# Will this change to a Trainium2 kernel pass its check?

The kernel runs 3 model parts in a row (swinl, fnetl, tinyllama) on the 8 cores of one Trainium2 chip. It is written with Tile and Bass and kept as a source tree under src/, which a build step joins into one file. The check builds it, runs it in the instruction-level simulator with the race detector on, and compares the outputs with a reference. The source before the change passes.

## The change

~~~diff
--- a/src/schedule.py
+++ b/src/schedule.py
@@ -90,16 +90,17 @@
     mlp.down(k, "c", (0, 2, 4), (k.dve, k.act))
     for i in range(3):
         mlp.send(k, "c", i)
-    mlp.up(k, "d", (6, 7, 0))
+    mlp.up(k, "d", (6, 7, 2))
     k.dve.wait(k.at["y0_zero"])
     mlp.finish(k, "c", 0, ((64, 128),))
     k.stream.until("w_gate0", k.at["xg1_sent"])
     fourier.residual(k)
     mlp.down(k, "d", (6, 2), (k.act, k.act))
-    warm(k, 6, 5, hot)
     fourier.positions(k, 0, 5, k.dve)
     fourier.positions(k, 1, 6, k.act)
     ln_mid.send(k, "e", k.at["xg1"])
+    for i in range(3):
+        mlp.send(k, "d", i)
     fourier.channels(k)
     first_norm.run(k)
     warm(k, 4, 7, hot)
@@ -116,6 +117,9 @@
     mlp.down(k, "e", (6, 2), (k.act, k.act))
     for a in range(2):
         rows.transpose(k, a, "x1g0", (2, 3))
+    for i in range(2):
+        mlp.send(k, "e", i, k.at["red2_2"])
+    mlp.finish(k, "d", 6, ((32, 64), (64, 80)), k.at["y0_read"])
     mlp2.add_parts(k, (2,), (0, 1))
     warm(k, 6, 7, hot)
     k.at["y1c_own"] = mlp2.second_norm(k, t["y1c"][:], 1)
@@ -125,20 +129,15 @@
     for a in range(2):
         mlp2.down(k, a, 0, (6, 2)[a], (k.act, k.act))
         mlp2.send(k, a, k.at["y1c_1"])
-    for batch, n in (("d", 3), ("e", 2)):
-        for i in range(n):
-            mlp.send(k, batch, i)
     k.stream.until("w_dn3_3", *(k.at[f"rede{i}_sent"] for i in range(2)))
     inputs.gain(k)
-    warm(k, 4, 7, hot)
     inputs.transposed(k)
     warm(k, 3, 6, hot)
     inputs.scale(k)
-    gate_up.matmuls(k, 0, {})
+    gate_up.matmuls(k, 0, {3: lambda: rest_rows(k)})
     gate_up.silu(k, 0)
     parts = lambda: mlp2.add_parts(k, (0, 1), (6, 7))
-    rows_d = lambda: mlp.finish(k, "d", 6, ((32, 64), (64, 80)), k.at["y0_read"])
-    gate_up.matmuls(k, 1, {1: parts, 4: lambda: rest_norm(k), 6: rows_d, 9: lambda: rest_rows(k), 12: lambda: gate_up.transpose(k, 0)})
+    gate_up.matmuls(k, 1, {1: parts, 5: lambda: rest_norm(k), 9: lambda: gate_up.transpose(k, 0)})
     gate_up.silu(k, 1)
     down.first_half(k)
     gate_up.transpose(k, 1)
~~~

## Review

The diff moves mlp.send for batches "d" and "e" earlier, changes mlp.up's banks for "d" from (6, 7, 0) to (6, 7, 2), and moves mlp.finish of "d" and rest_rows. Which calls surround these hunks in src/schedule.py, and what stands between the moved calls and their old places?

~~~text
$ cat -n src/schedule.py | sed -n '72,150p'
72	    mix.transpose(k, 2, 5)
73	    oproj.add(k, 1)
74	    oproj.add(k, 2)
75	    ln_in.more_columns(k)
76	    tables.spread(k, (2, 3, 5, 6))
77	    k.pe.wait(k.at["w_up1"])
78	    hot = t["w_up1"][:].rearrange("p k c -> p (k c)")[:, :512]
79	    warm(k, 4, 7, hot)
80	    ln_mid.normalize(k)
81	    ln_mid.transposed(k)
82	    ln_mid.send(k, "c")
83	    consts.pairs(k)
84	    fnetl_loads.bias_row(k, k.at["x1_1"])
85	    ln_mid.send(k, "d", k.at["h2cg"])
86	    k.stream.until("sin_d1", k.at["h2cg"])
87	    tables.transpose(k)
88	    warm(k, 15, 1, hot)
89	    mlp.up(k, "c", (4, 5, 6))
90	    mlp.down(k, "c", (0, 2, 4), (k.dve, k.act))
91	    for i in range(3):
92	        mlp.send(k, "c", i)
93	    mlp.up(k, "d", (6, 7, 0))
94	    k.dve.wait(k.at["y0_zero"])
95	    mlp.finish(k, "c", 0, ((64, 128),))
96	    k.stream.until("w_gate0", k.at["xg1_sent"])
97	    fourier.residual(k)
98	    mlp.down(k, "d", (6, 2), (k.act, k.act))
99	    warm(k, 6, 5, hot)
100	    fourier.positions(k, 0, 5, k.dve)
101	    fourier.positions(k, 1, 6, k.act)
102	    ln_mid.send(k, "e", k.at["xg1"])
103	    fourier.channels(k)
104	    first_norm.run(k)
105	    warm(k, 4, 7, hot)
106	    mlp.up(k, "e", (6, 7, 0))
107	    first_norm.send(k, 2, 1)
108	    k.stream.until("w_gate2", k.at["x1g2_1_sent"])
109	    warm(k, 6, 7, hot)
110	    rows.transpose(k, 2, "x1g2", (2, 3))
111	    first_norm.send(k, 0, 2, k.at["x1g2_1"])
112	    warm(k, 3, 7, hot)
113	    mlp2.up(k, 2, 3, (0, 1, 6, 5))
114	    mlp2.down(k, 2, 2, 4, (k.dve, k.act))
115	    k.stream.until("w_up33", k.at["red2_2_sent"])
116	    mlp.down(k, "e", (6, 2), (k.act, k.act))
117	    for a in range(2):
118	        rows.transpose(k, a, "x1g0", (2, 3))
119	    mlp2.add_parts(k, (2,), (0, 1))
120	    warm(k, 6, 7, hot)
121	    k.at["y1c_own"] = mlp2.second_norm(k, t["y1c"][:], 1)
122	    rows.send(k, "y1c", t["y1g"], t["y1c"], 2, 1, k.at["y1c_own"])
123	    k.stream.until("w_dn3_2", k.at["y1c_1_sent"], k.at["xT1_1"], *(k.at[f"redc{i}_sent"] for i in range(3)))
124	    mlp2.up(k, 0, 2, (6, 7))
125	    for a in range(2):
126	        mlp2.down(k, a, 0, (6, 2)[a], (k.act, k.act))
127	        mlp2.send(k, a, k.at["y1c_1"])
128	    for batch, n in (("d", 3), ("e", 2)):
129	        for i in range(n):
130	            mlp.send(k, batch, i)
131	    k.stream.until("w_dn3_3", *(k.at[f"rede{i}_sent"] for i in range(2)))
132	    inputs.gain(k)
133	    warm(k, 4, 7, hot)
134	    inputs.transposed(k)
135	    warm(k, 3, 6, hot)
136	    inputs.scale(k)
137	    gate_up.matmuls(k, 0, {})
138	    gate_up.silu(k, 0)
139	    parts = lambda: mlp2.add_parts(k, (0, 1), (6, 7))
140	    rows_d = lambda: mlp.finish(k, "d", 6, ((32, 64), (64, 80)), k.at["y0_read"])
141	    gate_up.matmuls(k, 1, {1: parts, 4: lambda: rest_norm(k), 6: rows_d, 9: lambda: rest_rows(k), 12: lambda: gate_up.transpose(k, 0)})
142	    gate_up.silu(k, 1)
143	    down.first_half(k)
144	    gate_up.transpose(k, 1)
145	    down.second_half(k)
146	    down.finish(k)
147	def rest_rows(k):
148	    mlp.finish(k, "e", 6, ((0, 32),), k.at["y0_read"])
149	    mlp.send_rest(k, k.at["y0d1"], k.at["y0e1"])
150	def rest_norm(k):
~~~

The lines show "d" and "e" sends stood at src/schedule.py:128-130, after line 123, with finish of "d" inside gate_up.matmuls at line 141. From the mlp calls in the diff: src/swinl/mlp.py, likely the module's file, is to show which tiles, semaphores and engines up, down, send, finish and send_rest use, and which waits they carry.

~~~text
$ cat -n src/swinl/mlp.py | sed -n '1,80p'
1	from src.common.gather import to_rank0
2	from src.common.lanes import copy
3	from src.common.types import ACT, OP
4	from src.swinl.config import BATCHES, HIDDEN_TILES
5	from src.swinl.ln_in import col
6	def up(k, batch, banks):
7	    nc, t = k.nc, k.t
8	    lo, hi = BATCHES[batch]
9	    blocks, arrivals = hi - lo, k.at[f"h2{batch}g"]
10	    w = t["w_up1"][:].rearrange("p k (c m) -> p k m c", m=HIDDEN_TILES)
11	    k.pe.wait(k.at["w_up1"])
12	    step = 6 // len(arrivals)
13	    outs, last = [], {}
14	    for i, arrived in enumerate(arrivals):
15	        for m in range(HIDDEN_TILES):
16	            if i == 0:
17	                k.take(banks[m])
18	                outs.append(k.arena.bank(banks[m])[:, : 128 * blocks])
19	            k.pe.wait(arrived)
20	            for kt in range(step * i, step * i + step):
21	                last[m] = nc.tensor.matmul(outs[m], lhsT=w[:, kt, m, :], rhs=t[f"h2{batch}g"][:, :, kt, :], start=kt == 0, stop=kt == 5)
22	            if i == len(arrivals) - 1:
23	                gelu(k, batch, m, outs[m], k.pe.mark(last[m]), banks[m])
24	def gelu(k, batch, m, out, ready, bank):
25	    blocks = BATCHES[batch][1] - BATCHES[batch][0]
26	    k.act.wait(ready)
27	    dst = k.t["hid" + batch][:, m].rearrange("p a (r b) -> p r a b", b=16)
28	    src = out.rearrange("p (r a b) -> p r a b", a=blocks, b=16)
29	    k.at[f"hid{batch}{m}"] = k.act.mark(k.nc.scalar.activation(dst, src, ACT.Gelu_apprx_tanh, bias=col(k, "b_up", m)))
30	    k.give([k.at[f"hid{batch}{m}"]], bank)
31	def down(k, batch, banks, lanes):
32	    nc, t = k.nc, k.t
33	    k.pe.wait(k.at["w_dn1"], *(k.at[f"hid{batch}{m}"] for m in range(HIDDEN_TILES)))
34	    lo, hi = BATCHES[batch]
35	    for i in range(hi - lo):
36	        done, b0 = [], banks[i % len(banks)]
37	        k.take(b0, b0 + 1)
38	        for n, lane in enumerate(lanes):
39	            out = k.arena.bank(b0 + n)[:, :384]
40	            for m in range(HIDDEN_TILES):
41	                inst = nc.tensor.matmul(out, lhsT=t["hid" + batch][:, m, i, :], rhs=t["w_dn1"][:, m, 384 * n : 384 * n + 384], start=m == 0, stop=m == 2)
42	            lane.wait(k.pe.mark(inst))
43	            done.append(copy(k, lane, t["part" + batch][:, i, 384 * n : 384 * n + 384], out))
44	            k.give([done[n]], b0 + n)
45	        k.at[f"part{batch}{i}"] = done
46	def send(k, batch, i, *after):
47	    dst, src = (k.t[name + batch][:, i, :] for name in ("red", "part"))
48	    k.exchange.send(f"red{batch}{i}", dst, src, k.at[f"part{batch}{i}"], *after, rearrange="R (S b) f -> S (R b) f")
49	def finish(k, batch, b0, rows, *after):
50	    nc, t = k.nc, k.t
51	    lo, hi = BATCHES[batch]
52	    k.take(b0, b0 + 1)
53	    for n in range(2):
54	        c, out = slice(384 * n, 384 * n + 384), k.arena.bank(b0 + n)[:, :384]
55	        nc.tensor.matmul(out, lhsT=t["ones"][:], rhs=t["b_dn1"][:, c], start=True, stop=False)
56	        for g in range(lo, hi):
57	            k.pe.wait(k.at[f"red{batch}{g - lo}"])
58	            at = 128 - 16 * g
59	            inst = nc.tensor.matmul(out, lhsT=t["wsel"][:, at : at + 128], rhs=t["red" + batch][:, g - lo, c], start=False, stop=g == hi - 1)
60	        k.dve.wait(k.pe.mark(inst), k.at["x1s1"], *after)
61	        for r0, r1 in rows:
62	            done = k.dve.mark(nc.vector.tensor_tensor(out=t["y0"][r0:r1, c], in0=out[r0:r1, :], in1=t["x1"][r0:r1, c], op=OP.add))
63	        k.give([done], b0 + n)
64	        k.at[f"y0{batch}{n}"] = done
65	        if batch == "c":
66	            k.exchange.send(f"xg{n}", t["xg"][:, :, c], t["y0"][80:128, c], done, repeat="R (a b) f -> S (R b) a f", sizes={"a": 3})
67	def send_rest(k, *after):
68	    rows = lambda r: [(k.t["y0ng"][16 * r : 16 * r + 16, g, :], k.t["y0"][16 * g : 16 * g + 16, :]) for g in range(5)]
69	    to_rank0(k, "y0ng", rows, *after)
~~~

src/swinl/mlp.py lines 16-30 and 37-44 bracket PSUM use in k.take and k.give; send goes through k.exchange (line 48), finish waits y0_read and x1s1 on k.dve (line 60). From those names: where are take, give, exchange, y0_read, y0_zero and x1s1 defined or set in src?

~~~text
$ grep -rnE 'def (take|give|mark|send|until|matmuls|to_rank0|wait|bank|warm)\b|exchange = |y0_read|y0_zero|x1s1|\by0d1|\by0e1|red2_2\b|BATCHES =|_sent"\]' src
src/swinl/ln_mid.py:16:    k.act.wait(m, k.at["x1s1"])
src/swinl/ln_mid.py:42:def send(k, batch, *after):
src/swinl/config.py:5:BATCHES = {"c": (5, 8), "d": (2, 5), "e": (0, 2)}
src/swinl/mlp.py:46:def send(k, batch, i, *after):
src/swinl/mlp.py:60:        k.dve.wait(k.pe.mark(inst), k.at["x1s1"], *after)
src/schedule.py:63:    k.at["y0_zero"] = k.pool.mark(nc.gpsimd.memset(t["y0"][:], 0.0))
src/schedule.py:67:    k.stream.until("sin_d0", k.at["mix_got2_sent"])
src/schedule.py:94:    k.dve.wait(k.at["y0_zero"])
src/schedule.py:96:    k.stream.until("w_gate0", k.at["xg1_sent"])
src/schedule.py:108:    k.stream.until("w_gate2", k.at["x1g2_1_sent"])
src/schedule.py:115:    k.stream.until("w_up33", k.at["red2_2_sent"])
src/schedule.py:123:    k.stream.until("w_dn3_2", k.at["y1c_1_sent"], k.at["xT1_1"], *(k.at[f"redc{i}_sent"] for i in range(3)))
src/schedule.py:131:    k.stream.until("w_dn3_3", *(k.at[f"rede{i}_sent"] for i in range(2)))
src/schedule.py:140:    rows_d = lambda: mlp.finish(k, "d", 6, ((32, 64), (64, 80)), k.at["y0_read"])
src/schedule.py:148:    mlp.finish(k, "e", 6, ((0, 32),), k.at["y0_read"])
src/schedule.py:149:    mlp.send_rest(k, k.at["y0d1"], k.at["y0e1"])
src/common/warm.py:1:def warm(k, n, bank, data, width=512):
src/common/arena.py:35:    def bank(self, b, n=1, dtype=F32):
src/common/stream.py:18:    def until(self, last, *after):
src/common/lanes.py:4:    def mark(self, inst):
src/common/lanes.py:8:    def wait(self, *marks):
src/common/exchange.py:4:    def send(self, name, dst, src, *after, **form):
src/common/exchange.py:11:        k.at[name + "_sent"] = sent, k.nc.gpsimd.remote_dma_broadcast_local_sem_inc
src/common/exchange.py:12:        k.sent.append(k.at[name + "_sent"])
src/common/gather.py:7:def to_rank0(k, name, pieces, *after):
src/common/kernel.py:14:        self.stream, self.exchange = Stream(self), Exchange(self)
src/common/kernel.py:19:    def take(self, *banks):
src/common/kernel.py:22:    def give(self, marks, *banks):
src/tinyllama/gate_up.py:5:def matmuls(k, c, between):
src/fnetl/mlp.py:38:def send(k, a, *after):
src/fnetl/rows.py:4:def send(k, name, dst, src, a, blocks, *after):
src/fnetl/first_norm.py:13:def send(k, a, blocks, *after):
src/fnetl/fourier.py:23:    k.at["y0_read"] = k.pe.mark(inst)
~~~

The grep shows take and give at src/common/kernel.py:19 and :22, exchange at :14, y0_read set at src/fnetl/fourier.py:23, y0_zero at src/schedule.py:63; the lines show no x1s1 or red2_2 assignment. Following take and give: what do they record, does a bank owner hold waits for the next taker, and which engine waits?

~~~text
$ cat -n src/common/kernel.py | sed -n '1,45p'
1	from src.common.arena import Arena
2	from src.common.exchange import Exchange
3	from src.common.lanes import Lane
4	from src.common.stream import Side, Stream
5	class Kernel:
6	    def __init__(self, tc, ins):
7	        self.tc, self.nc, self.ins = tc, tc.nc, ins
8	        nc = tc.nc
9	        self.pe, self.act, self.dve = Lane(tc, nc.tensor, "pe"), Lane(tc, nc.scalar, "act"), Lane(tc, nc.vector, "dve")
10	        self.pool, self.sp = Lane(tc, nc.gpsimd, "pool"), Lane(tc, nc.sync, "sp")
11	        self.arena = Arena(nc)
12	        self.t, self.at, self.sent = {}, {}, []
13	        self.bank_free = {b: () for b in range(8)}
14	        self.stream, self.exchange = Stream(self), Exchange(self)
15	        self.act_side, self.pool_side, self.sp_side = Side(self, self.act, "aside"), Side(self, self.pool, "pside"), Side(self, self.sp, "sside")
16	    def put(self, plan):
17	        for name, zone, offset, shape, dtype in plan:
18	            self.t[name] = self.arena.put(name, zone, offset, shape, dtype)
19	    def take(self, *banks):
20	        for b in banks:
21	            self.pe.wait(*self.bank_free[b])
22	    def give(self, marks, *banks):
23	        for b in banks:
24	            self.bank_free[b] = tuple(marks)
25	    def close(self, done, early):
26	        for sem, n in self.sent:
27	            self.pool.wait((sem, n))
28	        self.pool.mark(self.nc.gpsimd.memset(self.t["tiny"][:, 2:3], 0.0))
29	        early = dict(early)
30	        for name in list(early):
31	            for other in self.arena.aliases(name):
32	                early.setdefault(other, early[name])
33	        rest = [self.arena.psum[:]] + [t[:] for n, t in self.t.items() if n not in early]
34	        for lane in (self.pe, self.act, self.dve, self.pool):
35	            done[lane.sem, lane.n] = list(rest)
36	        for name, marks in early.items():
37	            for sem, n in marks:
38	                done.setdefault((sem, n), []).append(self.t[name][:])
~~~

From the earlier grep, src/common/exchange.py:4 defines send and lines 11-12 store the sent mark. Which engine issues the exchange, which marks does it wait for, and do the semaphores for each name come from one shared counter whose order the earlier "d" and "e" sends would change?

~~~text
$ cat -n src/common/exchange.py | sed -n '1,45p'
1	class Exchange:
2	    def __init__(self, k):
3	        self.k, self.n = k, 0
4	    def send(self, name, dst, src, *after, **form):
5	        k, tc = self.k, self.k.tc
6	        got, sent = tc.alloc_semaphore(f"got_{self.n}", fresh=True), tc.alloc_semaphore(f"sent_{self.n}")
7	        self.n += 1
8	        k.pool.wait(*after)
9	        i = k.nc.gpsimd.remote_dma_broadcast_einops(dst, src, remote_sem=got, local_sem=sent, **form)
10	        k.at[name] = got, i.ins.remote_sem_inc()
11	        k.at[name + "_sent"] = sent, k.nc.gpsimd.remote_dma_broadcast_local_sem_inc
12	        k.sent.append(k.at[name + "_sent"])
~~~

src/common/kernel.py:19-24 shows take makes the PE wait for the marks of the last give, and src/common/exchange.py:8 makes pool wait for the marks passed, with one fresh semaphore per name (line 6). The sends write remote redd and rede earlier. Following those destinations and y0ng from src/swinl/mlp.py:47 and :68: where are they placed, and what names are in those plans?

~~~text
$ grep -rnE '"(redd|rede|redc|y0ng|partd|parte|partc|red2|part2)|"red|"part|\.put\(' src
src/swinl/mlp.py:43:            done.append(copy(k, lane, t["part" + batch][:, i, 384 * n : 384 * n + 384], out))
src/swinl/mlp.py:45:        k.at[f"part{batch}{i}"] = done
src/swinl/mlp.py:47:    dst, src = (k.t[name + batch][:, i, :] for name in ("red", "part"))
src/swinl/mlp.py:48:    k.exchange.send(f"red{batch}{i}", dst, src, k.at[f"part{batch}{i}"], *after, rearrange="R (S b) f -> S (R b) f")
src/swinl/mlp.py:57:            k.pe.wait(k.at[f"red{batch}{g - lo}"])
src/swinl/mlp.py:59:            inst = nc.tensor.matmul(out, lhsT=t["wsel"][:, at : at + 128], rhs=t["red" + batch][:, g - lo, c], start=False, stop=g == hi - 1)
src/swinl/mlp.py:68:    rows = lambda r: [(k.t["y0ng"][16 * r : 16 * r + 16, g, :], k.t["y0"][16 * g : 16 * g + 16, :]) for g in range(5)]
src/swinl/mlp.py:69:    to_rank0(k, "y0ng", rows, *after)
src/swinl/plan.py:42:    ("partc", "w_l3", 51968, [128, 3, 768], BF16),
src/swinl/plan.py:43:    ("redc", "w_l3", 56576, [128, 3, 768], BF16),
src/swinl/plan.py:46:    ("parte", "w_l3", 65792, [128, 2, 768], BF16),
src/swinl/plan.py:49:    ("partd", "w_in", 6912, [128, 3, 768], BF16),
src/swinl/plan.py:50:    ("redd", "w_in", 11520, [128, 3, 768], BF16),
src/swinl/plan.py:51:    ("rede", "w_in", 16128, [128, 2, 768], BF16),
src/swinl/plan.py:53:    ("y0ng", "out", 0, [128, 5, 768], BF16),
src/schedule.py:19:        k.put(p)
src/schedule.py:23:        arrived = {"y0ng": ("y0ng", "y0ng_own"), "xg": ("xg0", "xg1"), "y1g": ("y1c_0", "y1c_1", "y1r", "y1r_own"), **{f"y2g{n}": (f"y2g_{n}",) for n in range(4)}}
src/schedule.py:31:        (y0[:640, :].rearrange("(g p) c -> p g c", p=128), t["y0ng"][:]),
src/schedule.py:115:    k.stream.until("w_up33", k.at["red2_2_sent"])
src/schedule.py:123:    k.stream.until("w_dn3_2", k.at["y1c_1_sent"], k.at["xT1_1"], *(k.at[f"redc{i}_sent"] for i in range(3)))
src/schedule.py:131:    k.stream.until("w_dn3_3", *(k.at[f"rede{i}_sent"] for i in range(2)))
src/common/kernel.py:18:            self.t[name] = self.arena.put(name, zone, offset, shape, dtype)
src/tinyllama/down.py:23:        done = lane.mark(nc.scalar.copy(t["part3"][:, c], bank) if n % 2 else nc.vector.tensor_copy(t["part3"][:, c], bank))
src/tinyllama/down.py:25:        k.exchange.send(f"red3_{n}", t["red3"][:, c], t["part3"][:, c], done, rearrange="R (S b) f -> S (R b) f")
src/tinyllama/down.py:35:        k.pe.wait(k.at[f"red3_{n}"])
src/tinyllama/down.py:37:        m = k.pe.mark(nc.tensor.matmul(y[rows, :], lhsT=t["wsel"][:, 128:160], rhs=t["red3"][:, 512 * n : 512 * n + 512], start=False, stop=True, skip_group_check=True))
src/tinyllama/plan.py:14:    ("part3", "w_dft", 28032, [128, 2048], BF16),
src/tinyllama/plan.py:15:    ("red3", "w_in", 0, [128, 2048], BF16),
src/fnetl/mlp.py:33:        done.append(copy(k, lane, t["part2"][:, a, 512 * n : 512 * n + 512], k.arena.bank(b0 + n)))
src/fnetl/mlp.py:35:    k.at[f"part2_{a}"] = done
src/fnetl/mlp.py:40:    k.exchange.send(f"red2_{a}", t["red2"][:, a, :], t["part2"][:, a, :], k.at[f"part2_{a}"], *after, rearrange="R (S b) f -> S (R b) f")
src/fnetl/mlp.py:50:        k.pe.wait(k.at[f"red2_{a}"])
src/fnetl/mlp.py:53:            inst = nc.tensor.matmul(v[64 * h : 64 * h + 64, :], lhsT=t["wsel"][:, at : at + 64], rhs=t["red2"][:, a, 512 * h : 512 * h + 512], start=False, stop=a == blocks[-1], skip_group_check=True)
src/fnetl/plan.py:28:    ("part2", "w_dft", 9216, [128, 3, 1024], BF16),
src/fnetl/plan.py:29:    ("red2", "out", 7680, [128, 3, 1024], BF16),
~~~

The grep places redd at w_in 11520 and rede at 16128, 4608 and 3072 bytes wide by their shapes, and partd at 6912, with parte in w_l3 at 65792. Earlier remote writes are safe only if these bytes hold no live tile. From those zone names: which tiles does every plan place in w_in and out?

~~~text
$ grep -rnE '"w_in"|"out",|"w_in|"w_l3", (6|7)[0-9]{4}' src
src/swinl/plan.py:3:    ("w_q", "w_in", 0, [128, 6, 384], BF16),
src/swinl/plan.py:4:    ("w_k", "w_in", 4608, [128, 6, 384], BF16),
src/swinl/plan.py:5:    ("w_v", "w_in", 9216, [128, 6, 384], BF16),
src/swinl/plan.py:6:    ("vtab", "w_in", 13824, [128, 3, 480], BF16),
src/swinl/plan.py:21:    ("xw", "w_in", 16704, [128, 2, 768], BF16),
src/swinl/plan.py:22:    ("p", "w_in", 19776, [128, 2, 4, 256], BF16),
src/swinl/plan.py:44:    ("h2eg", "w_l3", 61184, [128, 8, 6, 32], BF16),
src/swinl/plan.py:45:    ("hide", "w_l3", 64256, [128, 3, 2, 128], BF16),
src/swinl/plan.py:46:    ("parte", "w_l3", 65792, [128, 2, 768], BF16),
src/swinl/plan.py:47:    ("h2dg", "w_in", 0, [128, 8, 6, 48], BF16),
src/swinl/plan.py:48:    ("hidd", "w_in", 4608, [128, 3, 3, 128], BF16),
src/swinl/plan.py:49:    ("partd", "w_in", 6912, [128, 3, 768], BF16),
src/swinl/plan.py:50:    ("redd", "w_in", 11520, [128, 3, 768], BF16),
src/swinl/plan.py:51:    ("rede", "w_in", 16128, [128, 2, 768], BF16),
src/swinl/plan.py:53:    ("y0ng", "out", 0, [128, 5, 768], BF16),
src/common/arena.py:4:    "w_in": 24576,
src/tinyllama/plan.py:15:    ("red3", "w_in", 0, [128, 2048], BF16),
src/tinyllama/plan.py:16:    ("y2", "w_in", 21248, [128, 512], BF16),
src/tinyllama/plan.py:17:    ("square", "w_in", 22272, [128, 1024], BF16),
src/tinyllama/plan.py:18:    *((f"y2g{n}", "out", 19968 + 1024 * n, [128, 512], BF16) for n in range(4)),
src/fnetl/plan.py:24:    ("t1", "w_in", 19200, [128, 512], F32),
src/fnetl/plan.py:29:    ("red2", "out", 7680, [128, 3, 1024], BF16),
src/fnetl/plan.py:30:    ("y1g", "out", 13824, [128, 3, 1024], BF16),
~~~

The plans place w_v, vtab and xw under redd and rede, and nothing but y0ng at out 0. Hazards: a late reader of those three; y0 overwritten before its readers; banks 5, 6, 7 losing a wait through removed warm calls or the moved finish; pool stalled by red2_2. Where are these tiles read and banks taken?

~~~text
$ grep -rnE 'take\(|bank_free|t\["(xw|vtab|w_v|y0)"\]|"(xw|vtab|w_v)"|y0_own|warm\.py' src
src/swinl/mix.py:16:    k.take(bank)
src/swinl/ln_mid.py:27:        k.take(b)
src/swinl/mlp.py:17:                k.take(banks[m])
src/swinl/mlp.py:37:        k.take(b0, b0 + 1)
src/swinl/mlp.py:52:    k.take(b0, b0 + 1)
src/swinl/mlp.py:62:            done = k.dve.mark(nc.vector.tensor_tensor(out=t["y0"][r0:r1, c], in0=out[r0:r1, :], in1=t["x1"][r0:r1, c], op=OP.add))
src/swinl/mlp.py:66:            k.exchange.send(f"xg{n}", t["xg"][:, :, c], t["y0"][80:128, c], done, repeat="R (a b) f -> S (R b) a f", sizes={"a": 3})
src/swinl/mlp.py:68:    rows = lambda r: [(k.t["y0ng"][16 * r : 16 * r + 16, g, :], k.t["y0"][16 * g : 16 * g + 16, :]) for g in range(5)]
src/swinl/plan.py:5:    ("w_v", "w_in", 9216, [128, 6, 384], BF16),
src/swinl/plan.py:6:    ("vtab", "w_in", 13824, [128, 3, 480], BF16),
src/swinl/plan.py:21:    ("xw", "w_in", 16704, [128, 2, 768], BF16),
src/swinl/ln_in.py:23:    x, xn, ready = t["xw"], t["xn"], []
src/swinl/attention.py:9:    k.take(b0, b0 + 1)
src/swinl/attention.py:11:    k.pe.wait(k.at["flip"], *k.at[f"qk{m}"], k.at["vtab"])
src/swinl/attention.py:15:        v = t["vtab"][i : i + 32, m, :]
src/swinl/attention.py:44:        k.take(bank)
src/swinl/attention.py:60:        k.take(6 + m % 2)
src/swinl/loads.py:10:    out = [(f"x{i}", t["xw"][:, i, :], x[128 * i : 128 * i + 128, :]) for i in range(2)]
src/swinl/loads.py:12:    out += [("w_v", t["w_v"][:], runs(ins["swinl_w_v"])), ("w_o", t["w_o"][:], tiled(ins["swinl_w_o"]))]
src/swinl/loads.py:22:    k.at["vtab"] = k.act_side.load([(t["vtab"][32 * i : 32 * i + 32, :, :], table(i)) for i in range(4)])
src/swinl/qkv.py:14:    k.take(bank_q, bank_k)
src/swinl/qkv.py:33:    k.take(bank)
src/swinl/qkv.py:35:    k.pe.wait(k.at["w_v"], k.at["colb_in"], k.at["ones"])
src/swinl/qkv.py:38:        inst = nc.tensor.matmul(out, lhsT=t["hT"][:, kt, 128 * i : 128 * i + 128], rhs=t["w_v"][:, kt, :], start=False, stop=kt == 5)
src/swinl/oproj.py:3:    k.take(0, 1)
src/schedule.py:43:    k.stream.until("w_v")
src/schedule.py:61:    k.exchange.send("x_got", t["x_got"][:], t["xw"][:], k.at["x0"], k.at["x1"], k.at["w_v"], rearrange="R (S b) h f -> S (R b) h f")
src/schedule.py:63:    k.at["y0_zero"] = k.pool.mark(nc.gpsimd.memset(t["y0"][:], 0.0))
src/common/warm.py:2:    k.take(bank)
src/common/kernel.py:13:        self.bank_free = {b: () for b in range(8)}
src/common/kernel.py:19:    def take(self, *banks):
src/common/kernel.py:21:            self.pe.wait(*self.bank_free[b])
src/common/kernel.py:24:            self.bank_free[b] = tuple(marks)
src/tinyllama/down.py:11:    k.take(*BANKS)
src/tinyllama/down.py:28:    k.take(SUM)
src/tinyllama/inputs.py:14:        k.take(b)
src/tinyllama/gate_up.py:8:    k.take(*BANKS[c])
src/tinyllama/gate_up.py:30:    k.take(b)
src/fnetl/norm.py:6:    k.take(bank)
src/fnetl/tables.py:5:    k.take(7)
(48 lines in all)
~~~

The grep shows warm takes its bank itself (src/common/warm.py:2), as do qkv, attention and gate_up.py:8; w_v, vtab and xw readers lie in qkv.py, attention.py:15, ln_in.py:23 and the x_got send at schedule.py:61. From gate_up.matmuls in the diff: which banks does chunk 0 hold open while its key 3 runs rest_rows on banks 6 and 7?

~~~text
$ cat -n src/tinyllama/gate_up.py | sed -n '1,42p'
1	from src.common.types import ACT, BF16, OP
2	from src.tinyllama.config import CHUNKS
3	from src.tinyllama.inputs import ORDER
4	BANKS = ((0, 1), (4, 5))
5	def matmuls(k, c, between):
6	    nc, t = k.nc, k.t
7	    lo, hi = CHUNKS[c]
8	    k.take(*BANKS[c])
9	    for i, kt in enumerate(ORDER):
10	        k.pe.wait(k.at[f"hT3_{kt}"], k.at[f"w_gate{kt // 4}"], k.at[f"w_up3{kt // 4}"])
11	        for b, w in zip(BANKS[c], ("w_gate", "w_up3")):
12	            inst = nc.tensor.matmul(k.arena.bank(b)[:, : hi - lo], lhsT=t["hT3"][:, kt, :], rhs=t[w][:, kt, lo:hi], start=i == 0, stop=i == 15)
13	        if i in between:
14	            between[i]()
15	    k.at[f"gu{c}"] = k.pe.mark(inst)
16	def silu(k, c):
17	    nc, t = k.nc, k.t
18	    lo, hi = CHUNKS[c]
19	    g, u = (k.arena.bank(b)[:, : hi - lo] for b in BANKS[c])
20	    th, gated = t["th"][:, lo:hi], t["gated"][:, lo:hi]
21	    k.act.wait(k.at[f"gu{c}"], k.at["rms"])
22	    k.dve.wait(k.act.mark(nc.scalar.activation(th, g, ACT.Tanh, scale=t["ms"][:, 3:4])))
23	    k.dve.then(nc.vector.scalar_tensor_tensor(out=gated, in0=th, scalar=1.0, in1=g, op0=OP.add, op1=OP.mult))
24	    k.at[f"hid3_{c}"] = k.dve.mark(nc.vector.scalar_tensor_tensor(out=t["hid3"][:, lo:hi], in0=u, scalar=t["ms"][:, 4:5], in1=gated, op0=OP.mult, op1=OP.mult))
25	    k.give([k.at[f"hid3_{c}"]], *BANKS[c])
26	def transpose(k, c):
27	    nc, t = k.nc, k.t
28	    lo, hi = CHUNKS[c]
29	    b = 2 + c
30	    k.take(b)
31	    k.pe.wait(k.at[f"hid3_{c}"])
32	    pt = k.arena.bank(b, dtype=BF16)[:, :384].rearrange("p (k c) -> p k c", c=128)
33	    for j in range(3):
34	        at = lo + 128 * j
35	        w = min(128, hi - at)
36	        inst = nc.tensor.transpose(pt[:w, j, :], t["hid3"][:, at : at + w], t["ident"][:])
37	    k.act.wait(k.pe.mark(inst))
38	    if c == 0:
39	        done = k.act.mark(nc.scalar.copy(t["hidT3"][:, :3, :], pt))
40	    else:
41	        nc.scalar.copy(t["hidT3"][:, 3:5, :], pt[:, :2, :])
42	        done = k.act.mark(nc.scalar.copy(t["hidT3"][:64, 5, :], pt[:64, 2, :]))
~~~

gate_up.py:4 gives chunk 0 banks 0 and 1 and chunk 1 banks 4 and 5, so rest_rows on 6 and 7 touches neither open group. The move puts send_rest, hence to_rank0 for y0ng, before rest_norm. From src/common/gather.py:7: do the gathers share a semaphore, a branch or a wait whose order now changes?

~~~text
$ cat -n src/common/gather.py | sed -n '1,40p'
1	from concourse.libnrt import ArmIdentity
2	from concourse.replica_groups import CoreAddress, get_dma_mask_from_physical, logical_to_physical_core_id
3	def route(arm):
4	    phys = logical_to_physical_core_id(arm.logical - arm.logical % 8, arm.node_id_4)
5	    to = CoreAddress.from_physical(phys)
6	    return to.pnc, to.rid, get_dma_mask_from_physical(arm.pa.phys, phys)
7	def to_rank0(k, name, pieces, *after):
8	    got, sent = k.tc.alloc_semaphore(f"{name}_got", fresh=True), k.tc.alloc_semaphore(f"{name}_sent")
9	    n, g = len(pieces(0)), k.nc.gpsimd
10	    chip = [ArmIdentity(i, n=512) for i in range(8)]
11	    total = n * sum(route(arm)[2].bit_count() for arm in chip if arm.logical % 8)
12	    k.pool.wait(*after)
13	    for arm in g.switch_core_id():
14	        rank = arm.logical % 8
15	        engines = 0
16	        if rank:
17	            pid, rid, mask = route(arm)
18	            engines = mask.bit_count()
19	            for dst, src in pieces(rank):
20	                g.remote_dma(dst, src, remote_sem=got, local_sem=sent, pid=pid, routing_id=rid, dma_engine_mask=mask)
21	            g.sem_inc(got, total)
22	        if engines < 16:
23	            g.sem_inc(sent, n * (16 - engines))
24	    k.at[name] = got, total
25	    k.sent.append((sent, 16 * n))
26	    k.at[name + "_own"] = k.pool_side.load(pieces(0))
~~~

The move also puts the DVE write of y0 rows 32 to 80 earlier, guarded by y0_read, which the grep places at src/fnetl/fourier.py:23. Is that mark set after the final PE read of y0 or xg there, and which banks do positions, residual and channels take and give?

~~~text
$ cat -n src/fnetl/fourier.py | sed -n '1,60p'
1	from src.common.lanes import copy
2	def positions(k, n, bank, lane):
3	    nc, t = k.nc, k.t
4	    k.take(bank)
5	    k.pe.wait(k.at[f"xg{n}"], k.at["tT"])
6	    out = k.arena.bank(bank)[:, :384].rearrange("p (m c) -> p m c", c=128)
7	    for m in range(3):
8	        f = 3 * n + m
9	        for a in range(3):
10	            inst = nc.tensor.matmul(out[:, m, :], lhsT=t["xg"][:, a, 128 * f : 128 * f + 128], rhs=t["tT"][:, a].rearrange("p j c -> p (j c)"), start=a == 0, stop=a == 2)
11	    lane.wait(k.pe.mark(inst))
12	    k.at[f"pq{n}"] = copy(k, lane, t["pq"][:, 3 * n : 3 * n + 3].rearrange("p m j c -> p m (j c)"), out)
13	    k.give([k.at[f"pq{n}"]], bank)
14	def residual(k):
15	    nc, t = k.nc, k.t
16	    k.take(4)
17	    k.pe.wait(k.at["y0c1"])
18	    y = k.arena.bank(4)
19	    own, y0 = t["ident"][:, 80:128], t["y0"]
20	    nc.tensor.matmul(y[0:48, :], lhsT=own, rhs=y0[:, 0:512], start=True, stop=False, skip_group_check=True)
21	    nc.tensor.matmul(y[64:112, 0:256], lhsT=own, rhs=y0[:, 512:768], start=True, stop=False, skip_group_check=True)
22	    inst = nc.tensor.matmul(y[64:112, 256:512], lhsT=own, rhs=y0[:, 0:256], start=False, stop=False, skip_group_check=True)
23	    k.at["y0_read"] = k.pe.mark(inst)
24	def channels(k):
25	    nc, t = k.nc, k.t
26	    y = k.arena.bank(4)
27	    for j, name in enumerate(("cos_d", "sin_d")):
28	        for kt in range(8):
29	            k.pe.wait(k.at[f"{name}{kt // 4}"], k.at[f"pq{kt % 6 // 3}"])
30	            for h in range(2):
31	                inst = nc.tensor.matmul(
32	                    y[64 * h : 64 * h + 64, :],
33	                    lhsT=t["pq"][:, kt % 6, j, :],
34	                    rhs=t[name][:, kt, 512 * h : 512 * h + 512],
35	                    start=False,
36	                    stop=j == 1 and kt == 7,
37	                    skip_group_check=True,
38	                )
39	    k.at["fourier"] = k.pe.mark(inst)
~~~

gather.py:8 gives y0ng a fresh arrival semaphore and line 26 a load on pool_side; fourier.py:23 marks y0_read after the three y0 matmuls, and neither residual nor channels gives bank 4. Still open: do inputs.py and the fnetl users of banks 6 and 7 give them before the moved finishes, and do the loads on pool_side share a semaphore?

~~~text
$ grep -rnE 'give\(|pool_side|class Side|def load|alloc_semaphore|ORDER|take\(b\)|take\(\*banks|add_parts\(' src
src/swinl/mix.py:12:    k.give([k.at[f"mix{m}"]], 6 + m % 2)
src/swinl/mix.py:26:    k.give([k.at[f"mixT{m}"]], bank)
src/swinl/ln_mid.py:13:        k.give([k.at[f"x1s{n}"]], n)
src/swinl/ln_mid.py:27:        k.take(b)
src/swinl/ln_mid.py:40:    k.give([a], 2)
src/swinl/ln_mid.py:41:    k.give([b], 3)
src/swinl/mlp.py:30:    k.give([k.at[f"hid{batch}{m}"]], bank)
src/swinl/mlp.py:44:            k.give([done[n]], b0 + n)
src/swinl/mlp.py:63:        k.give([done], b0 + n)
src/swinl/ln_in.py:14:    k.give([k.at["cols_in"]], 2)
src/swinl/ln_in.py:48:    k.give([k.at["hT3"]], 0)
src/swinl/ln_in.py:49:    k.give([k.at["hT5"]], 1)
src/swinl/attention.py:39:    k.give([k.at[f"p{p}_1"]], b0, b0 + 1)
src/swinl/attention.py:55:    k.give([k.at[f"pT{p}"]], bank)
src/swinl/qkv.py:5:ORDER = (0, 4, 1, 2, 5, 3)
src/swinl/qkv.py:9:    for i, kt in enumerate(ORDER):
src/swinl/qkv.py:28:    k.give([dq], bank_q)
src/swinl/qkv.py:29:    k.give([dk], bank_k)
src/swinl/qkv.py:44:    k.give([k.at[f"v{i}"]], bank)
src/schedule.py:119:    mlp2.add_parts(k, (2,), (0, 1))
src/schedule.py:139:    parts = lambda: mlp2.add_parts(k, (0, 1), (6, 7))
src/common/stream.py:7:        self.ring = [k.tc.alloc_semaphore(f"load_{i}") for i in range(RING + HEAD)]
src/common/stream.py:33:class Side:
src/common/stream.py:36:    def load(self, parts, *after):
src/common/stream.py:37:        sem = self.k.tc.alloc_semaphore(f"{self.name}_{self.n}")
src/common/lanes.py:3:        self.e, self.sem, self.n, self.seen = engine, tc.alloc_semaphore(f"{name}_lane"), 0, {}
src/common/exchange.py:6:        got, sent = tc.alloc_semaphore(f"got_{self.n}", fresh=True), tc.alloc_semaphore(f"sent_{self.n}")
src/common/gather.py:8:    got, sent = k.tc.alloc_semaphore(f"{name}_got", fresh=True), k.tc.alloc_semaphore(f"{name}_sent")
src/common/gather.py:26:    k.at[name + "_own"] = k.pool_side.load(pieces(0))
src/common/kernel.py:15:        self.act_side, self.pool_side, self.sp_side = Side(self, self.act, "aside"), Side(self, self.pool, "pside"), Side(self, self.sp, "sside")
src/common/kernel.py:22:    def give(self, marks, *banks):
src/tinyllama/down.py:24:        k.give([done], BANKS[n])
src/tinyllama/inputs.py:4:ORDER = tuple(j for i in range(4) for j in (i, 4 + i, 8 + i, 12 + i))
src/tinyllama/inputs.py:14:        k.take(b)
src/tinyllama/inputs.py:29:        k.give([k.at[f"hT3_{kt}"]], b)
src/tinyllama/gate_up.py:3:from src.tinyllama.inputs import ORDER
src/tinyllama/gate_up.py:9:    for i, kt in enumerate(ORDER):
src/tinyllama/gate_up.py:25:    k.give([k.at[f"hid3_{c}"]], *BANKS[c])
src/tinyllama/gate_up.py:30:    k.take(b)
src/tinyllama/gate_up.py:44:    k.give([done], b)
(55 lines in all)
~~~

inputs.py:29 gives each bank with its hT3 mark, and stream.py:37 allocates a semaphore name per side load; the printed lines end before the fnetl gives, so that point stays open. Does the changed kernel pass the check?

## Verdict

1. The change sends "d" and "e" parts earlier, finishes them earlier, moves up "d" from bank 0 to bank 2 and drops two warm calls.
2. Remote bytes: redd is w_in 11520 to 16128 (11520 + 3*768*2), over w_v and vtab; rede is 16128 to 19200 (16128 + 2*768*2), over vtab and xw. p starts at 19776, t1 at 19200. The readers of w_v, vtab and xw printed (qkv.py:38, attention.py:15, ln_in.py:23, schedule.py:61) precede the h2 exchange, which mlp.py:19 waits for before the parts exist. Likely closed; the exchange's own waits were not read.
3. y0: finish waits for y0_read, marked after the y0 matmuls (fourier.py:20-23); xg sends rows 80 to 128, outside rows 0 to 80.
4. Banks: gate_up.py:4 holds 0, 1 and 4, 5; the finishes use 6 and 7. Down "e" at schedule.py:116 already takes 6 and 7 before finish "d". inputs.py:29 gives its banks. The fnetl gives before rest_rows were not printed: open, likely sound.
5. Semaphores: exchange.py:6 and gather.py:8 allocate fresh arrival semaphores; no count is shared there.
6. Blocking: the pool's wait for red2_2 follows its send, since schedule.py:115 already uses red2_2_sent. No wait on later work was seen.
7. The remote overwrite in step 2 weighs most; it comes out ordered, so the kernel likely passes.

Forecast: passes.

## The check

~~~text
tile_stack_swinl_fnetl_tinyllama.py: 38 modules, 1360 lines
Relative error of output 0 in the simulator: 4.185e-03
Relative error of output 1 in the simulator: 5.132e-03
Relative error of output 2 in the simulator: 6.487e-03
1 passed
~~~

## What the pass rests on

The check printed 1 passed, so no race was raised against the earlier sends on that run. The buffer choice that likely carries this is redd at w_in 11520, clear of h2dg at 0. From src/common/arena.py, where w_in is listed: does put refuse overlapping tiles, and how are the zone offsets formed?

~~~text
$ cat -n src/common/arena.py | sed -n '1,55p'
1	from src.common.types import F32
2	ZONES = {
3	    "const": 7680,
4	    "w_in": 24576,
5	    "w_o": 9216,
6	    "w_mlp1": 9216,
7	    "w_dft": 32768,
8	    "w_mlp2": 16384,
9	    "w_l3": 69632,
10	    "out": 25600,
11	    "x2": 17760,
12	}
13	class Arena:
14	    def __init__(self, nc):
15	        self.nc, at, self.base = nc, 0, {}
16	        total = sum(ZONES.values())
17	        self.slab = nc.alloc_sbuf_tensor("arena_slab", [128, total // 4], F32)
18	        start = nc.sbuf_base - total
19	        for zone, size in ZONES.items():
20	            self.base[zone] = start + at
21	            at += size
22	        self.psum = nc.alloc_psum_tensor("arena_psum", [128, 8 * 512], F32)
23	        self.span = {}
24	    def put(self, name, zone, offset, shape, dtype):
25	        size = 4 if dtype == F32 else 2
26	        for n in shape[1:]:
27	            size *= n
28	        assert offset % 32 == 0 and offset + size <= ZONES[zone], (name, offset, size)
29	        t = self.nc.alloc_sbuf_tensor_at(name, list(shape), dtype, offset=self.base[zone] + offset)
30	        self.span[name] = self.base[zone] + offset, self.base[zone] + offset + size
31	        return t
32	    def aliases(self, name):
33	        lo, hi = self.span[name]
34	        return [n for n, (a, b) in self.span.items() if n != name and a < hi and lo < b]
35	    def bank(self, b, n=1, dtype=F32):
36	        ap = self.psum[:, b * 512 : (b + n) * 512]
37	        return ap if dtype == F32 else ap.bitcast(dtype)
~~~

src/swinl/plan.py holds the redd, h2dg, hidd and partd entries. What do the neighbouring entries of the same zone hold?

~~~text
$ cat -n src/swinl/plan.py | sed -n '18,56p'
18	    ("rs", "const", 5056, [128, 3, 8], F32),
19	    ("st2", "const", 5152, [128, 12], F32),
20	    ("mv2", "const", 5216, [128, 4], F32),
21	    ("xw", "w_in", 16704, [128, 2, 768], BF16),
22	    ("p", "w_in", 19776, [128, 2, 4, 256], BF16),
23	    ("xn", "w_l3", 0, [128, 2, 768], BF16),
24	    ("hT", "w_l3", 3072, [128, 6, 256], BF16),
25	    ("qT", "w_l3", 6144, [128, 3, 256], BF16),
26	    ("kT", "w_l3", 7680, [128, 3, 256], BF16),
27	    ("v", "w_l3", 9216, [128, 2, 12, 33], BF16),
28	    ("pT", "w_l3", 10816, [128, 2, 8, 128], BF16),
29	    ("mix", "w_l3", 14912, [128, 3, 2, 128], BF16),
30	    ("mix_got", "w_l3", 17984, [128, 3, 2, 128], BF16),
31	    ("mixT", "w_l3", 19520, [128, 2, 3, 4, 32], BF16),
32	    ("x_got", "w_l3", 21056, [128, 2, 768], BF16),
33	    ("b_v", "w_l3", 24128, [1, 384], BF16),
34	    ("x1", "x2", 0, [128, 768], F32),
35	    ("xn2", "x2", 3072, [128, 768], BF16),
36	    ("y0", "x2", 4608, [128, 768], BF16),
37	    ("h2c", "x2", 6144, [128, 6, 48], BF16),
38	    ("h2d", "x2", 6720, [128, 6, 48], BF16),
39	    ("h2e", "x2", 7296, [128, 6, 32], BF16),
40	    ("h2cg", "w_l3", 45056, [128, 8, 6, 48], BF16),
41	    ("hidc", "w_l3", 49664, [128, 3, 3, 128], BF16),
42	    ("partc", "w_l3", 51968, [128, 3, 768], BF16),
43	    ("redc", "w_l3", 56576, [128, 3, 768], BF16),
44	    ("h2eg", "w_l3", 61184, [128, 8, 6, 32], BF16),
45	    ("hide", "w_l3", 64256, [128, 3, 2, 128], BF16),
46	    ("parte", "w_l3", 65792, [128, 2, 768], BF16),
47	    ("h2dg", "w_in", 0, [128, 8, 6, 48], BF16),
48	    ("hidd", "w_in", 4608, [128, 3, 3, 128], BF16),
49	    ("partd", "w_in", 6912, [128, 3, 768], BF16),
50	    ("redd", "w_in", 11520, [128, 3, 768], BF16),
51	    ("rede", "w_in", 16128, [128, 2, 768], BF16),
52	    ("xg", "x2", 7680, [128, 3, 768], BF16),
53	    ("y0ng", "out", 0, [128, 5, 768], BF16),
54	]
~~~

src/swinl/ln_mid.py:42 defines the send that fills h2dg on the cores, which mlp.up reads. Which marks does that send wait for?

~~~text
$ cat -n src/swinl/ln_mid.py | sed -n '1,60p'
1	from src.common import norm
2	from src.common.types import ACT, BF16, OP
3	from src.swinl.config import BATCHES, EPS
4	from src.swinl.ln_in import col
5	def normalize(k):
6	    nc, t = k.nc, k.t
7	    for n in range(2):
8	        y = k.arena.bank(n)[:, :384]
9	        k.dve.wait(k.at[f"x1_{n}"])
10	        m = k.dve.mark(nc.vector.bn_stats(out=t["st2"][:, 6 * n : 6 * n + 6], in_=y))
11	        k.act.wait(m)
12	        k.at[f"x1s{n}"] = k.act.mark(nc.scalar.copy(t["x1"][:, 384 * n : 384 * n + 384], y))
13	        k.give([k.at[f"x1s{n}"]], n)
14	    ready = norm.finish(k, t["st2"][:], t["mv2"][:], EPS, m)
15	    m = norm.shift(k, t["mv2"][:], ready)
16	    k.act.wait(m, k.at["x1s1"])
17	    k.at["xn2_1"] = k.act.mark(nc.scalar.activation(t["xn2"][:, 384:], t["x1"][:, 384:], ACT.Identity, bias=t["mv2"][:, 2:3], scale=t["mv2"][:, 1:2]))
18	    k.dve.wait(k.at["x1s0"])
19	    k.at["xn2_0"] = k.dve.mark(nc.vector.tensor_scalar(out=t["xn2"][:, :384], in0=t["x1"][:, :384], scalar1=t["mv2"][:, 0:1], scalar2=t["mv2"][:, 1:2], op0=OP.subtract, op1=OP.mult))
20	def transposed(k):
21	    nc, t = k.nc, k.t
22	    banks = []
23	    xn = t["xn2"][:].rearrange("p (c k) -> p k c", k=6)
24	    k.pe.wait(k.at["xn2_0"], k.at["xn2_1"])
25	    for half in range(2):
26	        b = 2 + half
27	        k.take(b)
28	        pt = k.arena.bank(b, dtype=BF16).rearrange("p (k c) -> p k c", c=128)
29	        for j in range(3):
30	            kt = 3 * half + j
31	            inst = nc.tensor.transpose(pt[:, j, :], xn[:, kt, :], t["ident"][:])
32	        (k.dve, k.act)[half].wait(k.pe.mark(inst), k.at["cols"])
33	        banks.append(pt)
34	    for batch, (lo, hi) in BATCHES.items():
35	        for j in range(3):
36	            src, dst = [b[:, j, 16 * lo : 16 * hi] for b in banks], t["h2" + batch]
37	            a = k.dve.mark(nc.vector.tensor_scalar(out=dst[:, j, :], in0=src[0], scalar1=col(k, "g_m", j), scalar2=col(k, "b_m", j), op0=OP.mult, op1=OP.add))
38	            b = k.act.mark(nc.scalar.activation(dst[:, 3 + j, :], src[1], ACT.Identity, bias=col(k, "b_m", 3 + j), scale=col(k, "g_m", 3 + j)))
39	        k.at["h2" + batch] = [a, b]
40	    k.give([a], 2)
41	    k.give([b], 3)
42	def send(k, batch, *after):
43	    src, dst, marks = k.t["h2" + batch], k.t[f"h2{batch}g"], k.at["h2" + batch]
44	    parts = ((0, 3, marks[:1]), (3, 6, marks[1:])) if batch == "c" else ((0, 6, marks),)
45	    for i, (lo, hi, ready) in enumerate(parts):
46	        out = dst[:, :, lo:hi, :].rearrange("p r k c -> p r (k c)")
47	        k.exchange.send(f"h2{batch}g{i}", out, src[:, lo:hi, :].rearrange("p k c -> p (k c)"), ready, *after, repeat="R p c -> S p R c")
48	    k.at[f"h2{batch}g"] = [k.at[f"h2{batch}g{i}"] for i in range(len(parts))]
~~~

src/common/arena.py:28 checks offset against zone size and alignment; no overlap test stands in put. ln_mid.send calls exchange.send at line 47, and schedule.py:101 makes its "e" call wait for xg1, sent after up "d" but before down "d" on every core. Does a redd laid over hidd then race?

In the run that passed, redd lay apart from hidd. A sender's pool waits for xg1 and its own partd marks before a redd send; a receiver's xg1 follows its up "d" but precedes its down "d". Formerly the y1c_1 wait stood before the sends. With redd at w_in 2304 to 6912 (2304 + 3*768*2), it covers hidd at 4608 to 6912 (4608 + 3*3*128*2), so remote writes should race with those reads.

~~~diff
--- a/src/swinl/plan.py
+++ b/src/swinl/plan.py
@@ -47,7 +47,7 @@
     ("h2dg", "w_in", 0, [128, 8, 6, 48], BF16),
     ("hidd", "w_in", 4608, [128, 3, 3, 128], BF16),
     ("partd", "w_in", 6912, [128, 3, 768], BF16),
-    ("redd", "w_in", 11520, [128, 3, 768], BF16),
+    ("redd", "w_in", 2304, [128, 3, 768], BF16),
     ("rede", "w_in", 16128, [128, 2, 768], BF16),
     ("xg", "x2", 7680, [128, 3, 768], BF16),
     ("y0ng", "out", 0, [128, 5, 768], BF16),
~~~

Data race: the build should succeed, and the race detector likely raises RaceCondition between the remote DMA write of redd block 1 or 2 and the PE matmul reads of hidd in mlp.down for batch "d".

~~~text
tile_stack_swinl_fnetl_tinyllama.py: 38 modules, 1360 lines
E   concourse.bass_interp.WorkerRaceCondition: Worker process crashed during simulation: 1 (exit code 1), 2 (exit code 1), 3 (exit code 1), 4 (exit code 1), 5 (exit code 1), 6 (exit code 1), 7 (exit code 1)
E   Worker 1 raised bass_rust.RaceCondition: Multi-core race on timed_kernel/redd_151: prior op issued by core 0, current op issued by core 0 (detected on core 0)
E   WRITE(timed_kernel/redd_151) without proper synchronization with prior op READ(timed_kernel/hidd_149) which is core 0 PE instruction #426, but this WRITE is only synchronized with core 0 PE instructions through #425.
E   Prior Instruction I-1146 :  PE Matmult wait:S[act_lane]>=51 out=[dt.float32@arena_psum_set+3072:[[4096, 128], [1, 384]]] in=[dt.bfloat16@timed_kernel/w_dn1_110_set:[[2304, 128], [1, 384]], dt.bfloat16@timed_kernel/hidd_149_set+256:[[1152, 128], [1, 128]]] start_tensor_calc=True stop_tensor_calc=False tile_size=(128, 128) tile_position=(0, 0)  layer=timed_kernel
E   Current Instruction I-1188 :  PL RemoteDMABroadcastHostgenTriggerAnt wait:S[act_lane]>=53 out=[dt.bfloat16@timed_kernel/redd_151_set+768:[[2304, 128], [1, 768]]] in=[dt.bfloat16@timed_kernel/partd_150_set+768:[[2304, 128], [1, 768]]] contiguous_bytes=1536 remote_sem=152 remote_sem_name=got_14 local_sem_update=SyncUpdate(sync_type='semaphore', id=153, ant_name='sent_14', update_mode='sem-add-imm', update_value=16, update_reg=None) src_stride_d=4194304 src_stride_i=262144 src_stride_j=0 dst_stride_s=4194304 dst_stride_i=262144 dst_stride_j=0 dim_i=16 dim_j=1 dst_shared=False cce=0 cce_dtype=0 replica_group_size=8 port_peer_only=False  layer=timed_kernel
E   Prior READ AP: PhysicalAccessPattern(ap=[[1152, 128], [1, 128]], offset=256, dtype=dt.bfloat16, dynamic_ap_info=None, memref='timed_kernel/hidd_149', memsetref='timed_kernel/hidd_149_set', shape_register=None, bass_ap=None)
E   Current WRITE AP: PhysicalAccessPattern(ap=[[2304, 16], [1, 768]], offset=768, dtype=dt.bfloat16, dynamic_ap_info=None, memref='timed_kernel/redd_151', memsetref='timed_kernel/redd_151_set', shape_register=None, bass_ap=None)
E   Shadow view of prior READ:352
E   Shadow view of current WRITE:912
E   Prior Instruction Traceback:
E     File "test_sim_stack_swinl_fnetl_tinyllama.py", line 1161, in test_tile_stack_swinl_fnetl_tinyllama
E       _rtest()
E     File "test_sim_stack_swinl_fnetl_tinyllama.py", line 867, in test_tile_stack_swinl_fnetl_tinyllama
E       _ret = tile_stack_swinl_fnetl_tinyllama_kernel(tc, ins, outs)
E     File "src/main.py:6, in tile_stack_swinl_fnetl_tinyllama_kernel
E       schedule__run(tc, ins, outs)
E     File "src/schedule.py:22, in schedule__run
E       schedule__body(k)
E     File "src/schedule.py:98, in schedule__body
E       swinl_mlp__down(k, "d", (6, 2), (k.act, k.act))
E     File "src/swinl/mlp.py:41, in swinl_mlp__down
E       inst = nc.tensor.matmul(out, lhsT=t["hid" + batch][:, m, i, :], rhs=t["w_dn1"][:, m, 384 * n : 384 * n + 384], start=m == 0, stop=m == 2)
E   Current Instruction Traceback:
E     File "test_sim_stack_swinl_fnetl_tinyllama.py", line 1161, in test_tile_stack_swinl_fnetl_tinyllama
E       _rtest()
E     File "test_sim_stack_swinl_fnetl_tinyllama.py", line 867, in test_tile_stack_swinl_fnetl_tinyllama
E       _ret = tile_stack_swinl_fnetl_tinyllama_kernel(tc, ins, outs)
E     File "src/main.py:6, in tile_stack_swinl_fnetl_tinyllama_kernel
E       schedule__run(tc, ins, outs)
E     File "src/schedule.py:22, in schedule__run
E       schedule__body(k)
E     File "src/schedule.py:103, in schedule__body
E       swinl_mlp__send(k, "d", i)
E     File "src/swinl/mlp.py:48, in swinl_mlp__send
E       k.exchange.send(f"red{batch}{i}", dst, src, k.at[f"part{batch}{i}"], *after, rearrange="R (S b) f -> S (R b) f")
E     File "src/common/exchange.py:9, in send
E       i = k.nc.gpsimd.remote_dma_broadcast_einops(dst, src, remote_sem=got, local_sem=sent, **form)
E     File "concourse/bass.py", line 830, in remote_dma_broadcast_einops
E   caused by RuntimeError: in instruction I-1188: OpDebugInfo(OpDebugInfoData { op_name: None, tensorizer_id: None, filename: Some("tile_stack_swinl_fnetl_tinyllama.py"), lineno: Some(54), bass_funcname: Some("common_exchange__Exchange.send"), kernel_name: Some("test_tile_stack_swinl_fnetl_tinyllama:timed_kernel"), 
E   (The other workers' errors are in this exception's `raised`, and on stderr.)
1 failed
~~~

## Why

In the version that passed, src/swinl/plan.py places redd at w_in 11520 and hidd at 4608 to 6912, so the moved "d" sends (src/schedule.py:103) write no byte of hidd. For these sends mlp.send makes the pool wait for the part marks of the send's own block, not of later blocks. The run with redd at 2304, over hidd, failed with RaceCondition: core 0's send of block 1 waited for act_lane 53 and was synchronized with PE through #425, while PE #426 (mlp.py:41) read hidd of block 2. Both sides are core 0; the runs do not isolate other cores' writes, rede, y0 or the banks. In these runs redd apart from hidd held, with the sends late or early; redd over hidd failed where block 1's early send was unordered with block 2's read.

Read before the verdict: src/schedule.py:72-150, src/swinl/mlp.py:1-80, src/common/kernel.py:1-45, src/common/exchange.py:1-45, src/tinyllama/gate_up.py:1-42, src/common/gather.py:1-40, src/fnetl/fourier.py:1-60.
